# Will this change to a Trainium2 kernel pass its check?

The kernel runs 3 model parts in a row (fnetb, mingru, cerebras) on the 8 cores of one Trainium2 chip. It is written with Tile and Bass and kept as a source tree under src/, which a build step joins into one file. The check builds it, runs it in the instruction-level simulator with the race detector on, and compares the outputs with a reference. The source before the change passes.

## The change

~~~diff
--- a/src/cerebras/intake.py
+++ b/src/cerebras/intake.py
@@ -1,12 +1,12 @@
 from concourse import mybir
 from src.common.flip import gained
-from src.common.tick import wait
+from src.common.tick import wait, waits
 from src.cerebras.config import BIAS, GAIN
 A, IDENTITY = mybir.AluOpType, mybir.ActivationFunctionType.Identity
-def normalize(core, arrived):
+def normalize(core):
     c, (x, rows, st) = core, core.names("row_in", "rows_in", "stat_in")
     for eng in (c.DVE, c.ACT):
-        wait(eng, c.pool, arrived)
+        waits(eng, [c.links.rows.now, c.links.stats.now])
     a = c.act.by(c.ACT.activation(rows[:, 512:768], x[:, 512:768], IDENTITY, bias=st[:, 3:4], scale=st[:, 2:3]))
     d = c.dve.by(c.DVE.tensor_scalar(rows[:, 0:512], x[:, 0:512], st[:, 0:1], st[:, 2:3], op0=A.subtract, op1=A.mult))
     for tick in (c.dve, c.act):
--- a/src/common/exchange.py
+++ b/src/common/exchange.py
@@ -71,15 +71,10 @@
         self.arms(lambda arm, rank: 0, lambda rank: self.core.POOL.nop().then_inc(tick.sem, 1) if rank < 2 else None, settle=False)
         tick.arrives(1)
         return tick.now
-    def fan_out(self, arrived, theirs, mine, await_=()):
-        G, transfer = self.core.POOL, self.transfer
-        def send(arm, rank):
-            to = range(rank, 8, 2) if rank < 2 else ()
-            return sum(transfer(arm, r, arrived, theirs, mine(rank), share_out) for r in to)
-        def landed(rank):
-            for tick in await_:
-                G.wait_ge(tick.sem, 8)
-        return self.arms(send, landed if await_ else None, settle=False)
+    def fan_out(self, arrived, theirs, mine):
+        to = lambda rank: range(rank, 8, 2) if rank < 2 else ()
+        self.arms(lambda arm, rank: sum(self.transfer(arm, r, arrived, theirs, mine(rank), share_out) for r in to(rank)))
+        arrived.arrives(8)
     def swap(self, arrived, theirs, mine):
         send = lambda arm, rank: sum(self.transfer(arm, r, arrived, theirs(rank % 2), mine(r)) for r in (rank, rank ^ 1))
         return self.arms(send, lambda rank: self.core.POOL.wait_ge(arrived.sem, 32))
--- a/src/common/norm.py
+++ b/src/common/norm.py
@@ -6,7 +6,7 @@
 IDENTITY, SQRT = mybir.ActivationFunctionType.Identity, mybir.ActivationFunctionType.Sqrt
 def halves(core):
     return [core.bank[h][:, 0:384] for h in (0, 1)]
-def stats(core, pieces, eps, centred, ready=(), keep=None, of="", quick=False):
+def stats(core, pieces, eps, centred, ready=(), keep=None, of="", quick=False, between=None):
     c, raw = core, core.mem["raw" + of]
     for i in (0, 1):
         if ready:
@@ -20,6 +20,8 @@
     if keep is not None:
         c.holds(c.act, keep)
         c.kept = a
+    if between:
+        between()
     wait(c.DVE, c.dve, v)
     c.holds(c.dve, raw)
     return aggregate(c, raw[:], eps, centred, of, quick)
--- a/src/plan.py
+++ b/src/plan.py
@@ -26,10 +26,11 @@
     first, y, o = [*up, *down, *keys(0, 2), *gates[:1]], sides[:3], sides[3:]
     rows = [lambda: wait(core.SP, *core.table[2].now), *tables, *early_rows, *(row for pair in zip(first, small) for row in pair), *first[len(small) :]]
     rows.insert(rows.index(down[3]), lambda: core.stream.keep(DEEP))
+    rows.insert(rows.index(up[2]), ("first sum sent",))
     deep, shallow = (lambda: core.stream.keep(DEEP)), (lambda: core.stream.keep(DEPTH))
     rows += [*gates[1:3], shallow, *gates[3:], *keys(2, 4), *y, *o, *keys(4, 7), deep, *early(0, 2), *keys(7, 10), *gated[:2], ("steps sent",)]
     rows += [*gated[2:], shallow, *keys(10, 12), ("third sum sent",), *keys(12, 14), *gated_down, deep, *early(2, 8), shallow, *keys(14, 16)]
     rows += [*heads[:3], *later(8, 9), ("block sent",), *heads[3:4], ("rows sent",), *heads[4:6], *later(9, 12), *heads[6:], *later(12, 16)]
-    rows += [*dense[:4], ("mix sent",), *dense[4:5], ("x sent",), *dense[5:]]
+    rows += [*dense[:4], ("mix sent",), *dense[4:7], ("x sent",), *dense[7:]]
     core.stream.list(rows)
 
--- a/src/schedule.py
+++ b/src/schedule.py
@@ -22,7 +22,8 @@
     with c.section("all layers"):
         fnet_layer(c)
         gates_part(c)
-        attention(c, hand_over(c, gated_part(c)))
+        hand_over(c, gated_part(c))
+        attention(c)
         dense_part(c)
     rows = lambda ap, h, g: ap.rearrange("(g h a b) d -> h a g (b d)", g=4, h=2, b=4)[h, :, g : g + 2]
     wide = lambda ap, g: ap.rearrange("g (a b) d -> a g (b d)", b=4)[:, g : g + 2]
@@ -58,6 +59,8 @@
         tokens.add(c, k)
     ready = tokens.evacuate(c)
     sums.send(c, 0, columns.product(c, 1, ready))
+    c.marks["first sum sent"] = c.sum_sent
+    c.stream.pump()
     columns.product(c, 0, ready)
     c.columns.build(0)
     preload(c, F.Sqrt)
@@ -72,9 +75,10 @@
     c.columns.build(1)
     gates.biases(c)
     down.product(c, 0, xt, hid[0])
-def turn_over(c, e, ready, eps, centred, xt, gain, bias=None, keep=None, idle=0, function=None):
+def turn_over(c, e, ready, eps, centred, xt, gain, bias=None, keep=None, idle=0, function=None, flips=""):
     pieces = norm.halves(c)
-    counted = norm.stats(c, pieces, eps, centred, ready, keep, quick=True)
+    counted = norm.stats(c, pieces, eps, centred, ready, keep, quick=True, between=lambda: c.keys.flip(flips[:1]))
+    c.keys.flip(flips[1:])
     warm(c, idle)
     if centred:
         d, a = norm.scale(c, pieces, centred, counted)
@@ -95,7 +99,6 @@
     c.keys.flip("a")
     warm(c, 26)
     flipped = flip(c, mem["xt1"], [(c.dve, norm.diagonal(c, counted))], mem["keep"], mem["diag"], mingru.GAIN)
-    c.keys.flip("dddd")
     ready = sums.share(c, 1, mem["xt1"], flipped)
     send_rows(c, 0, (0, 1), mem["keep"])
     c.holds(c.dve, mem["keep"])
@@ -110,9 +113,9 @@
     c.stream.pump()
     c.late = Late(c.ACT, c.rank_on_act)
     prepared = trail.prepare(c, sided)
-    c.keys.flip("aaaaaa")
+    c.keys.flip("aaaaaadd")
     received = carry.receive(c)
-    c.keys.flip("aaaaaaa")
+    c.keys.flip("aaaaaaaa")
     counts = trail.trail(c, carry.combine(c, received), prepared)
     c.stream.pump()
     product = lambda s: out.product(c, s, "go", 6, lambda f: (c.dve, counts[s, f]), "out_bias")
@@ -123,18 +126,18 @@
     product(0)
 def gated_part(c):
     mem = c.mem
-    c.keys.flip("adada")
+    c.keys.flip("ada")
     summed = sums.receive(c, 2)
     c.stream.pump()
     wait(c.ACT, *c.rows_sent)
-    ready = turn_over(c, 2, summed, mingru.EPS, False, mem["xt0"], mingru.MLP_GAIN, keep=mem["keep"], idle=16, function=F.Silu)
+    ready = turn_over(c, 2, summed, mingru.EPS, False, mem["xt0"], mingru.MLP_GAIN, keep=mem["keep"], idle=8, function=F.Silu, flips="aa")
     counts = gated.up(c, mem["xt0"], ready)
     preload(c, F.Sqrt)
     c.stream.pump()
     sums.send(c, 3, blocks.product(c, 0, counts), s=0)
     c.marks["block sent"] = c.links.pass_on(c.links.block_sent)
     c.stream.pump()
-    c.keys.flip("adadadadadadad")
+    c.keys.flip("adadadadadadada")
     return counts
 def hand_over(c, counts):
     summed = sums.receive(c, 3)
@@ -145,26 +148,26 @@
     wait(c.POOL, c.act, a)
     wait(c.POOL, c.dve, d)
     c.links.fan_out(c.links.rows, c.mem["row_in"][:], lambda h: rows[64 * h : 64 * h + 64])
-    c.marks["rows sent"] = c.links.pass_on(c.links.rows_sent)
-    c.stream.pump()
     counted = norm.stats(c, [rows[:, 0:384], rows[:, 384:768]], cerebras.EPS, True, [(c.act, a), (c.dve, d)], quick=True)
     wait(c.POOL, *counted[1])
-    stat, both = c.mem["stat"][:, 0:4], (c.links.rows, c.links.stats)
-    v = c.links.fan_out(c.links.stats, c.mem["stat_in"][:, 0:4], lambda h: stat[64 * h : 64 * h + 64], both)
+    stat = c.mem["stat"][:, 0:4]
+    c.links.fan_out(c.links.stats, c.mem["stat_in"][:, 0:4], lambda h: stat[64 * h : 64 * h + 64])
+    c.marks["rows sent"] = c.links.pass_on(c.links.rows_sent)
+    c.stream.pump()
     c.holds(c.pool, *c.names("rows", "row_in", "stat", "stat_in"))
     c.holds(c.dve, rows)
-    return v
 def residual(c):
     x_slice, row_in = c.mem["x_slice"], c.mem["row_in"]
+    wait(c.POOL, *c.links.rows.now)
     c.sliced = c.links.swap(c.links.slices, lambda h: x_slice[64 * h : 64 * h + 64, :], lambda r: row_in[:, 192 * (r % 4) : 192 * (r % 4) + 192])
     c.holds(c.pool, row_in, x_slice)
-def attention(c, arrived):
+def attention(c):
     mem = c.mem
     c.stream.pump()
     c.keys.flip("adad")
     assert c.keys.n == BANKS
     c.stream.pump()
-    normalized = intake.normalize(c, arrived)
+    normalized = intake.normalize(c)
     warm(c, 8)
     ready = intake.flip(c, normalized)
     warm(c, 6)
~~~

## Review

The diff rewrites fan_out in src/common/exchange.py so that arms is called without settle=False and without a landed callback, and arrived.arrives(8) follows. This look opens that file to ask what arms does with settle and with its second argument, which semaphores transfer increments, and what the Pool queue waits for.

~~~text
$ cat -n src/common/exchange.py | sed -n '1,80p'
1	from concourse.libnrt import PhysicalAddress
2	from concourse.replica_groups import get_dma_mask_from_physical, logical_to_physical_core_id
3	from src.common.tick import Tick, wait
4	ARMS = 128
5	def route(arm, rank):
6	    there = PhysicalAddress.from_phys(logical_to_physical_core_id(arm.logical - arm.logical % 8 + rank))
7	    return dict(pid=there.pnc, routing_id=there.rid, dma_engine_mask=get_dma_mask_from_physical(arm.pa.phys, there.phys))
8	def engines(to):
9	    return bin(to["dma_engine_mask"]).count("1")
10	def share_out(arm, rank):
11	    to, narrow = route(arm, rank), min(route(arm, r)["dma_engine_mask"] for r in range(8))
12	    if to["dma_engine_mask"] != narrow:
13	        to["dma_engine_mask"] &= ~narrow
14	    assert engines(to) == 8, to
15	    return to
16	class Links:
17	    def __init__(self, core):
18	        tick = lambda name: Tick(core.tc, name, fresh=True)
19	        self.core = core
20	        self.sent, self.lent, self.cast, self.read = (tick(n) for n in ("sent", "lent", "cast", "read"))
21	        self.pair, self.shared = ([tick(f"{n}{e}") for e in range(k)] for n, k in (("pair", 5), ("shared", 3)))
22	        self.ends, self.mix, self.x = (tick(n) for n in ("ends_in", "mix_in", "x_in"))
23	        self.mix_sent, self.x_sent = tick("mix_sent"), tick("x_sent")
24	        self.shares = tick("shares_in")
25	        self.rows, self.stats, self.slices = (tick(n) for n in ("rows_in", "stats_in", "slices_in"))
26	        self.block_sent, self.rows_sent = tick("block_sent"), tick("rows_sent")
27	        self.hello = tick("hello")
28	        self.root = [[tick(f"root{i}{h}") for h in range(2 if i == 1 else 1)] for i in range(3)]
29	        self.reads = dict.fromkeys(range(8), 0)
30	        self.waited = dict.fromkeys(range(8), 0)
31	    def to_pair(self, arrived, read, theirs, mine):
32	        c = self.core
33	        for arm in c.POOL.switch_core_id(n=ARMS):
34	            c.POOL.remote_dma(theirs, mine, arrived.sem, read.sem, **route(arm, arm.logical % 8 ^ 1))
35	        arrived.arrives(16)
36	        read.arrives(16)
37	        return c.pool.by(c.POOL.nop())
38	    def gather(self, arrived, theirs, mine, settle=True, pattern="R p f -> S p R f", read=None):
39	        c, G, read = self.core, self.core.POOL, read or self.cast
40	        G.remote_dma_broadcast_einops(theirs, mine, arrived.sem, read.sem, repeat=pattern)
41	        read.arrives(G.remote_dma_broadcast_local_sem_inc)
42	        arrived.arrives(16)
43	        if settle:
44	            wait(G, *read.now)
45	        c.pool.by(G.nop())
46	    def deal(self, arrived, theirs, mine):
47	        c, G = self.core, self.core.POOL
48	        G.remote_dma_broadcast_einops(theirs, mine, arrived.sem, self.cast.sem, rearrange="R p (S f) -> S p R f")
49	        self.cast.arrives(G.remote_dma_broadcast_local_sem_inc)
50	        arrived.arrives(16)
51	        wait(G, *self.cast.now)
52	        c.pool.by(G.nop())
53	    def arms(self, send, landed=None, settle=True):
54	        c, after = self.core, dict(self.reads)
55	        for arm in c.POOL.switch_core_id(n=ARMS):
56	            rank = arm.logical % 8
57	            after[rank] = self.reads[rank] + send(arm, rank)
58	            if landed:
59	                if settle and after[rank] > self.waited[rank]:
60	                    c.POOL.wait_ge(self.read.sem, after[rank])
61	                landed(rank)
62	        self.reads = after
63	        if landed and settle:
64	            self.waited = dict(after)
65	        return c.pool.by(c.POOL.nop())
66	    def transfer(self, arm, rank, arrived, theirs, mine, by=route):
67	        to = by(arm, rank)
68	        self.core.POOL.remote_dma(theirs, mine, arrived.sem, self.read.sem, **to)
69	        return engines(to)
70	    def pass_on(self, tick):
71	        self.arms(lambda arm, rank: 0, lambda rank: self.core.POOL.nop().then_inc(tick.sem, 1) if rank < 2 else None, settle=False)
72	        tick.arrives(1)
73	        return tick.now
74	    def fan_out(self, arrived, theirs, mine, await_=()):
75	        G, transfer = self.core.POOL, self.transfer
76	        def send(arm, rank):
77	            to = range(rank, 8, 2) if rank < 2 else ()
78	            return sum(transfer(arm, r, arrived, theirs, mine(rank), share_out) for r in to)
79	        def landed(rank):
80	            for tick in await_:
~~~

Lines 53-69 answer: without landed, arms waits for nothing: it runs the sends, adds to reads and counts a Pool nop; transfer passes arrived.sem and read.sem to the copy; the wait on read.sem stands in arms and needs both landed and settle. Hazards: rows, stat, row_in, stat_in released before the copies finish, flips and stream marks reordered. This look, from the diff's hunks, asks what src/schedule.py issues around them.

~~~text
$ cat -n src/schedule.py | sed -n '90,169p'
90	    c.stream.pump()
91	    c.keys.flip("a")
92	    kept = finish.rows(c, norm.stats(c, norm.halves(c), fnetb.EPS, True, summed, quick=True))
93	    c.keys.flip("aaaaaa")
94	    counted = finish.mean_square(c, kept, mingru.EPS)
95	    c.keys.flip("a")
96	    warm(c, 26)
97	    flipped = flip(c, mem["xt1"], [(c.dve, norm.diagonal(c, counted))], mem["keep"], mem["diag"], mingru.GAIN)
98	    c.keys.flip("dddd")
99	    ready = sums.share(c, 1, mem["xt1"], flipped)
100	    send_rows(c, 0, (0, 1), mem["keep"])
101	    c.holds(c.dve, mem["keep"])
102	    c.holds(c.act, mem["keep"])
103	    preload(c, F.Sigmoid)
104	    gates.forget_and_feed(c, mem["xt1"], 0, ready[0])
105	    begun = sides.begin(c, mem["xt1"])
106	    gates.forget_and_feed(c, mem["xt1"], 1, ready[1])
107	    joined = carry.join(c, scan.ends(c))
108	    sided = sides.end(c, mem["xt1"], begun)
109	    carry.exchange(c, joined)
110	    c.stream.pump()
111	    c.late = Late(c.ACT, c.rank_on_act)
112	    prepared = trail.prepare(c, sided)
113	    c.keys.flip("aaaaaa")
114	    received = carry.receive(c)
115	    c.keys.flip("aaaaaaa")
116	    counts = trail.trail(c, carry.combine(c, received), prepared)
117	    c.stream.pump()
118	    product = lambda s: out.product(c, s, "go", 6, lambda f: (c.dve, counts[s, f]), "out_bias")
119	    sums.send(c, 2, product(1))
120	    c.marks["third sum sent"] = c.sum_sent
121	    c.stream.pump()
122	    preload(c, F.Sqrt)
123	    product(0)
124	def gated_part(c):
125	    mem = c.mem
126	    c.keys.flip("adada")
127	    summed = sums.receive(c, 2)
128	    c.stream.pump()
129	    wait(c.ACT, *c.rows_sent)
130	    ready = turn_over(c, 2, summed, mingru.EPS, False, mem["xt0"], mingru.MLP_GAIN, keep=mem["keep"], idle=16, function=F.Silu)
131	    counts = gated.up(c, mem["xt0"], ready)
132	    preload(c, F.Sqrt)
133	    c.stream.pump()
134	    sums.send(c, 3, blocks.product(c, 0, counts), s=0)
135	    c.marks["block sent"] = c.links.pass_on(c.links.block_sent)
136	    c.stream.pump()
137	    c.keys.flip("adadadadadadad")
138	    return counts
139	def hand_over(c, counts):
140	    summed = sums.receive(c, 3)
141	    rows = c.mem["rows"]
142	    a, d = sums.copy(c, 0, rows, [n for _, n in summed])
143	    c.gated = counts
144	    wait(c.POOL, *c.links.cast.now)
145	    wait(c.POOL, c.act, a)
146	    wait(c.POOL, c.dve, d)
147	    c.links.fan_out(c.links.rows, c.mem["row_in"][:], lambda h: rows[64 * h : 64 * h + 64])
148	    c.marks["rows sent"] = c.links.pass_on(c.links.rows_sent)
149	    c.stream.pump()
150	    counted = norm.stats(c, [rows[:, 0:384], rows[:, 384:768]], cerebras.EPS, True, [(c.act, a), (c.dve, d)], quick=True)
151	    wait(c.POOL, *counted[1])
152	    stat, both = c.mem["stat"][:, 0:4], (c.links.rows, c.links.stats)
153	    v = c.links.fan_out(c.links.stats, c.mem["stat_in"][:, 0:4], lambda h: stat[64 * h : 64 * h + 64], both)
154	    c.holds(c.pool, *c.names("rows", "row_in", "stat", "stat_in"))
155	    c.holds(c.dve, rows)
156	    return v
157	def residual(c):
158	    x_slice, row_in = c.mem["x_slice"], c.mem["row_in"]
159	    c.sliced = c.links.swap(c.links.slices, lambda h: x_slice[64 * h : 64 * h + 64, :], lambda r: row_in[:, 192 * (r % 4) : 192 * (r % 4) + 192])
160	    c.holds(c.pool, row_in, x_slice)
161	def attention(c, arrived):
162	    mem = c.mem
163	    c.stream.pump()
164	    c.keys.flip("adad")
165	    assert c.keys.n == BANKS
166	    c.stream.pump()
167	    normalized = intake.normalize(c, arrived)
168	    warm(c, 8)
169	    ready = intake.flip(c, normalized)
~~~

The lines of src/common/exchange.py showed the new fan_out blocks nothing on Pool. The diff also adds a mark in src/plan.py and moves another. This look asks how the stream rows and marks are listed there and in what order.

~~~text
$ cat -n src/plan.py | sed -n '1,40p'
1	from src.cerebras import config as cerebras_config
2	from src.cerebras import plan as cerebras
3	from src.common import columns, consts, shared
4	from src.common.stream import DEEP, DEPTH
5	from src.common.tick import wait
6	from src.fnetb import config as fnetb_config
7	from src.fnetb import plan as fnetb
8	from src.mingru import config as mingru_config
9	from src.mingru import plan as mingru
10	def place(core):
11	    for table in (consts.PLAN, columns.PLAN, shared.PLAN, fnetb.TENSORS, mingru.TENSORS, cerebras.TENSORS):
12	        core.mem.plan(table)
13	    core.columns.list(core.early, fnetb_config.COLUMNS)
14	    core.columns.list(core.small, mingru_config.COLUMNS + cerebras_config.COLUMNS)
15	def stream(core):
16	    ins, values = core.ins, core.mem["values"]
17	    keys = lambda first, last: cerebras.keys(ins, first, last)
18	    early = lambda a, b: cerebras.values(ins, values, a, b, "values, first half")
19	    later = lambda a, b: cerebras.values(ins, values, a, b, "values, second half")
20	    first = (("gain_row", "fnetb_g_b0"), ("bias_row", "fnetb_b_b0"), ("down_bias", "fnetb_b_m0down"))
21	    last = (("out_bias", "mingru_b_o"), ("v_bias", "cerebras_b_v"), ("o_bias", "cerebras_b_o"), ("end_bias", "cerebras_b_down"))
22	    early_rows = core.columns.loads(0) + [lambda v=v: consts.put(core, core.early, *v) for v in first]
23	    small = core.columns.loads(1) + [lambda v=v: consts.put(core, core.last, *v) for v in last]
24	    tables, up, down, gates, sides = fnetb.tables(ins), fnetb.up(ins), fnetb.down(ins), mingru.gates(ins), mingru.sides(ins)
25	    gated, gated_down, heads, dense = mingru.up(ins), mingru.down(ins), cerebras.heads(ins), cerebras.dense(ins)
26	    first, y, o = [*up, *down, *keys(0, 2), *gates[:1]], sides[:3], sides[3:]
27	    rows = [lambda: wait(core.SP, *core.table[2].now), *tables, *early_rows, *(row for pair in zip(first, small) for row in pair), *first[len(small) :]]
28	    rows.insert(rows.index(down[3]), lambda: core.stream.keep(DEEP))
29	    deep, shallow = (lambda: core.stream.keep(DEEP)), (lambda: core.stream.keep(DEPTH))
30	    rows += [*gates[1:3], shallow, *gates[3:], *keys(2, 4), *y, *o, *keys(4, 7), deep, *early(0, 2), *keys(7, 10), *gated[:2], ("steps sent",)]
31	    rows += [*gated[2:], shallow, *keys(10, 12), ("third sum sent",), *keys(12, 14), *gated_down, deep, *early(2, 8), shallow, *keys(14, 16)]
32	    rows += [*heads[:3], *later(8, 9), ("block sent",), *heads[3:4], ("rows sent",), *heads[4:6], *later(9, 12), *heads[6:], *later(12, 16)]
33	    rows += [*dense[:4], ("mix sent",), *dense[4:5], ("x sent",), *dense[5:]]
34	    core.stream.list(rows)
~~~

Line 27 of src/plan.py interleaves first with small, and the diff puts a mark before up[2], so later rows wait for it. Lines 95-137 and 164-165 of src/schedule.py keep the keys total: -4+2+1-2+2+1=0 flips. This look, from core.stream and DEEP at line 4, asks how marks, pump and keep bound the loads.

~~~text
$ cat -n src/common/stream.py | sed -n '1,70p'
1	from src.common.arena import REGION
2	from src.common.tick import Tick, wait, waits
3	UNIT, UNITS, DEPTH, DEEP = 1536, REGION["ring"][1] // 1536, 6, 9
4	RUN = 1536
5	PART = 2048
6	def cut(out, source):
7	    shape = out.shape
8	    n, d = (1, shape[1]) if len(shape) == 2 else shape[1:]
9	    run = RUN if 2 * d > RUN else None
10	    if len(shape) == 2:
11	        k = -(-2 * d // PART)
12	        return [(out[:, i * d // k : (i + 1) * d // k], source[:, i * d // k : (i + 1) * d // k], run) for i in range(k)]
13	    if run:
14	        return [(out[:, i, :], source[:, i, :], run) for i in range(n)]
15	    step = -(-n // -(-2 * n * d // PART))
16	    return [(out[:, i : min(i + step, n), :], source[:, i : min(i + step, n), :], None) for i in range(0, n, step)]
17	class Load:
18	    def __init__(self, name, source, shape, units, at):
19	        self.name, self.source, self.shape, self.units, self.at = name, source, shape, units, at
20	        self.tensor, self.landed, self.freed = None, [], None
21	class Stream:
22	    def __init__(self, core):
23	        self.core, self.ticks = core, [Tick(core.tc, f"load{i}") for i in range(DEEP)]
24	        self.rows, self.loads, self.by_name, self.next, self.head, self.issued = [], [], {}, 0, 0, 0
25	        self.flown, self.depth = [], DEPTH
26	        self.placed = {}
27	    def list(self, rows):
28	        for row in rows:
29	            if callable(row) or len(row) != 4:
30	                self.rows.append(row)
31	                continue
32	            name, source, shape, units = row
33	            if self.head % UNITS + units > UNITS:
34	                self.head += UNITS - self.head % UNITS
35	            load = Load(name, source, shape, units, self.head)
36	            self.head += units
37	            self.rows.append(load)
38	            self.loads.append(load)
39	            self.by_name[name] = load
40	    def keep(self, depth):
41	        self.depth = depth
42	    def pump(self):
43	        while self.next < len(self.rows) and self.write(self.rows[self.next]):
44	            self.next += 1
45	    def write(self, row):
46	        c = self.core
47	        if isinstance(row, Load):
48	            return self.ring_load(row)
49	        if callable(row):
50	            row()
51	            return True
52	        if len(row) == 1:
53	            if row[0] in c.marks:
54	                wait(c.SP, *c.marks[row[0]])
55	            return row[0] in c.marks
56	        if row[4] not in c.free:
57	            return False
58	        self.placed[row[0]] = self.fly(row[3], row[1], row[2], c.free[row[4]])
59	        return True
60	    def fly(self, out, source, tensor, free):
61	        c, raised = self.core, []
62	        for to, piece, run in cut(out, source):
63	            tick = self.ticks[len(self.flown) % DEEP]
64	            if len(self.flown) >= self.depth:
65	                wait(c.SP, *self.flown[-self.depth])
66	            waits(c.SP, free)
67	            self.flown.append((tick, tick.by(c.SP.dma_start(out=to, in_=piece, max_dma_last_dim=run), 16)))
68	            raised.append(self.flown[-1])
69	            c.holds(tick, tensor)
70	        return raised
~~~

Line 153 of src/schedule.py once passed both ticks to the blocking fan_out; no wait on the arrival of rows or stats stands in the new hand_over. This look, from the diff's hunks at lines 22 and 58-79, asks in what order fnet_layer pumps, sends the first sum, and calls turn_over.

~~~text
$ cat -n src/schedule.py | sed -n '14,90p'
14	F = mybir.ActivationFunctionType
15	def run(tc, ins, outs):
16	    c = Core(tc, ins, outs)
17	    plan.place(c)
18	    plan.stream(c)
19	    c.turned, c.keys, c.pairs, c.scanned = [], Keys(c), 0, [0, 0]
20	    c.parts = [[c.nc.dram_tensor(f"gather{i}{h}", [4, 128, 768], BF) for h in (0, 1)] for i in (0, 1)]
21	    c.third = c.nc.dram_tensor("gather2", [128, 1536], BF)
22	    with c.section("all layers"):
23	        fnet_layer(c)
24	        gates_part(c)
25	        attention(c, hand_over(c, gated_part(c)))
26	        dense_part(c)
27	    rows = lambda ap, h, g: ap.rearrange("(g h a b) d -> h a g (b d)", g=4, h=2, b=4)[h, :, g : g + 2]
28	    wide = lambda ap, g: ap.rearrange("g (a b) d -> a g (b d)", b=4)[:, g : g + 2]
29	    stores = [(rows(outs[i][:, :], h, g), wide(part[:, :, :], g)) for i, parts in enumerate(c.parts) for h, part in enumerate(parts) for g in (0, 2)]
30	    for some in (stores, [(outs[2][:, :], c.third[:, :])]):
31	        store(c, some)
32	def store(c, pairs):
33	    for arm in c.tc.SwitchCoreId([mybir.EngineType.SP], n=128):
34	        if arm.logical % 8 == 0:
35	            for out, source in pairs:
36	                c.SP.dma_start(out=out, in_=source)
37	def send_rows(c, i, parities, t):
38	    v = c.links.to_root(c.links.root[i][parities[0]], lambda r: c.parts[i][r % 2][r // 2], t[:], [r for r in range(8) if r % 2 in parities])
39	    c.rows_sent = (c.pool, v)
40	    c.holds(c.pool, t, *(c.parts[i][h] for h in parities))
41	def fnet_layer(c):
42	    consts.load(c)
43	    tables.load(c)
44	    c.stream.pump()
45	    consts.build(c)
46	    c.slots = [slots(c.DVE, c.rank_on_dve), slots(c.ACT, c.rank_on_act)]
47	    c.places = Places(c.DVE, c.rank_on_dve)
48	    blocks.mark_own(c)
49	    c.owned = c.dve.now
50	    warm(c, 36)
51	    c.links.greet(c.table[5].now)
52	    spare(c)
53	    angles.turn(c, 0)
54	    angles.turn(c, 1)
55	    for k in range(8):
56	        if k + 2 < 8:
57	            angles.turn(c, k + 2)
58	        tokens.add(c, k)
59	    ready = tokens.evacuate(c)
60	    sums.send(c, 0, columns.product(c, 1, ready))
61	    columns.product(c, 0, ready)
62	    c.columns.build(0)
63	    preload(c, F.Sqrt)
64	    summed = sums.receive(c, 0)
65	    c.stream.pump()
66	    xt = c.mem["xt0"]
67	    ready = turn_over(c, 0, summed, fnetb.EPS, True, xt, fnetb.GAIN, fnetb.BIAS, idle=12, function=F.Gelu_apprx_tanh)
68	    hid = up.up(c, xt, ready, lambda: (tables.spread_rows(c), prepare.build(c)))
69	    c.stream.pump()
70	    sums.send(c, 1, down.product(c, 1, xt, hid[1]))
71	    preload(c, F.Sqrt)
72	    c.columns.build(1)
73	    gates.biases(c)
74	    down.product(c, 0, xt, hid[0])
75	def turn_over(c, e, ready, eps, centred, xt, gain, bias=None, keep=None, idle=0, function=None):
76	    pieces = norm.halves(c)
77	    counted = norm.stats(c, pieces, eps, centred, ready, keep, quick=True)
78	    warm(c, idle)
79	    if centred:
80	        d, a = norm.scale(c, pieces, centred, counted)
81	        flipped = flip(c, xt, [(c.dve, d), (c.act, a)], c.mem["rows"], c.mem["ident"], gain, bias)
82	    else:
83	        flipped = flip(c, xt, [(c.dve, norm.diagonal(c, counted)), (c.act, c.kept)], keep, c.mem["diag"], gain)
84	    preload(c, function)
85	    warm(c, 12)
86	    return sums.share(c, e, xt, flipped)
87	def gates_part(c):
88	    mem = c.mem
89	    summed = sums.receive(c, 1)
90	    c.stream.pump()
~~~

The diff releases rows, row_in, stat and stat_in on a Pool tick that no longer follows the arrival of rows and stats. This look asks, over all of src/, where these tiles are placed and which lines name the links ticks rows, stats and read.

~~~text
$ grep -rnE '"rows"|row_in|rows_in|stat_in|"stat"|stats\.now|links\.rows|links\.stats|links\.read\b|x_slice|links\.slices|c\.sliced|"first sum|rows_sent|sum_sent' src
src/schedule.py:39:    c.rows_sent = (c.pool, v)
src/schedule.py:81:        flipped = flip(c, xt, [(c.dve, d), (c.act, a)], c.mem["rows"], c.mem["ident"], gain, bias)
src/schedule.py:120:    c.marks["third sum sent"] = c.sum_sent
src/schedule.py:129:    wait(c.ACT, *c.rows_sent)
src/schedule.py:141:    rows = c.mem["rows"]
src/schedule.py:147:    c.links.fan_out(c.links.rows, c.mem["row_in"][:], lambda h: rows[64 * h : 64 * h + 64])
src/schedule.py:148:    c.marks["rows sent"] = c.links.pass_on(c.links.rows_sent)
src/schedule.py:152:    stat, both = c.mem["stat"][:, 0:4], (c.links.rows, c.links.stats)
src/schedule.py:153:    v = c.links.fan_out(c.links.stats, c.mem["stat_in"][:, 0:4], lambda h: stat[64 * h : 64 * h + 64], both)
src/schedule.py:154:    c.holds(c.pool, *c.names("rows", "row_in", "stat", "stat_in"))
src/schedule.py:158:    x_slice, row_in = c.mem["x_slice"], c.mem["row_in"]
src/schedule.py:159:    c.sliced = c.links.swap(c.links.slices, lambda h: x_slice[64 * h : 64 * h + 64, :], lambda r: row_in[:, 192 * (r % 4) : 192 * (r % 4) + 192])
src/schedule.py:160:    c.holds(c.pool, row_in, x_slice)
src/schedule.py:175:    send_rows(c, 1, (0,), mem["rows"])
src/common/sums.py:28:    c.sum_sent = c.pool, c.links.to_pair(c.links.pair[e], c.links.sent, into[:], out[:])
src/common/norm.py:27:    c, st = core, core.mem["stat" + of]
src/common/norm.py:42:    c, st, i = core, core.mem["stat" + of], EPS.index(eps)
src/common/norm.py:54:    c, st = core, core.mem["stat" + of]
src/common/norm.py:59:    c, st = core, core.mem["stat" + of]
src/common/norm.py:62:    c, st, diag = core, core.mem["stat"], core.mem["diag"]
src/common/norm.py:68:    c, st, rows, n = core, core.mem["stat" + of], core.mem["rows" + of], pieces[0].shape[1]
src/common/shared.py:4:    "send": ("act", 12288, (128, 768), BF), "rows": ("act", 13824, (128, 768), BF), "keep": ("act", 15360, (128, 768), BF),
src/common/shared.py:6:    "stat": ("act", 39424, (128, 8), F32), "raw": ("act", 39456, (128, 12), F32), "spare": ("act", 39520, (128, 8), F32),
src/common/exchange.py:25:        self.rows, self.stats, self.slices = (tick(n) for n in ("rows_in", "stats_in", "slices_in"))
src/common/exchange.py:26:        self.block_sent, self.rows_sent = tick("block_sent"), tick("rows_sent")
src/common/exchange.py:100:                c.POOL.nop().then_inc(self.rows_sent.sem, 1)
src/fnetb/finish.py:7:    c, st, V, counts = core, core.mem["stat"], core.DVE, []
src/fnetb/finish.py:20:    c, mem, st = core, core.mem, core.mem["stat"]
src/fnetb/finish.py:25:        ins = c.ACT.activation(mem["rows"][:, at], mem["keep"][:, at], SQUARE, scale=768**-0.5, accum_out=total[:, h : h + 1])
src/fnetb/finish.py:29:    c.holds(c.act, *c.names("rows", "square_sums", "keep"))
src/cerebras/intake.py:7:    c, (x, rows, st) = core, core.names("row_in", "rows_in", "stat_in")
src/cerebras/intake.py:13:        c.holds(tick, *c.names("row_in", "rows_in", "stat_in"))
src/cerebras/intake.py:23:            ins = c.PE.matmul(c.bank[h][:, 64 * i : 64 * i + 64], lhsT=mem["rows_in"][:, at : at + 128], rhs=mem["ident"][0:64, 0:64], start=True, stop=True)
src/cerebras/intake.py:32:    c.holds(c.pe, *c.names("rows_in", "ident"), c.bank[0], c.bank[1])
src/cerebras/widen.py:18:        c.holds(tick, x, rows, mem["stat"])
src/cerebras/plan.py:6:    "row_in": ("act", 16896, (64, 768), BF), "rows_in": ("act", 23040, (64, 768), BF), "stat_in": ("act", 39584, (64, 8), F32),
src/cerebras/plan.py:13:    "x_slice": ("act", 30752, (128, 192), BF), "peak": ("act", 31136, (64, 16), F32), "y_own": ("act", 31200, (128, 192), BF),
src/cerebras/out.py:7:    wait(c.PE, c.pool, c.sliced)
src/cerebras/out.py:8:    c.PE.matmul(out, lhsT=mem["ident"][:], rhs=mem["x_slice"][:], start=True, stop=False)
src/cerebras/out.py:18:    c.holds(c.pe, *c.names("ident", "x_slice", "ones", "o_bias", "all_mix"), c.bank[0])
~~~

The grep placed rows, row_in, rows_in, stat, stat_in and x_slice in region act at lines of src/common/shared.py and src/cerebras/plan.py; stream.py line 55 stops pump at an unset mark. From those lines and the changed keys flips, this look asks what other placements exist, and where class Keys, BANKS and ring_load lie.

~~~text
$ grep -rnE ': \("[a-z]+", [0-9]+, \(|class Keys|BANKS|REGION =|def ring_load|residual\(|pass_on\(c|x sent"' src
src/schedule.py:4:from src.cerebras.keys import BANKS, Keys
src/schedule.py:135:    c.marks["block sent"] = c.links.pass_on(c.links.block_sent)
src/schedule.py:148:    c.marks["rows sent"] = c.links.pass_on(c.links.rows_sent)
src/schedule.py:157:def residual(c):
src/schedule.py:165:    assert c.keys.n == BANKS
src/schedule.py:174:    residual(c)
src/common/arena.py:3:REGION = {"const": (0, 7168), "keys": (7168, 49152), "values": (56320, 49152), "ring": (105472, 67584), "act": (173056, 39744)}
src/common/stream.py:71:    def ring_load(self, load):
src/common/shared.py:3:    "xt0": ("act", 0, (128, 2, 6, 128), BF), "xt1": ("act", 3072, (128, 2, 6, 128), BF), "hidden": ("act", 6144, (128, 12, 256), BF),
src/common/shared.py:4:    "send": ("act", 12288, (128, 768), BF), "rows": ("act", 13824, (128, 768), BF), "keep": ("act", 15360, (128, 768), BF),
src/common/shared.py:6:    "stat": ("act", 39424, (128, 8), F32), "raw": ("act", 39456, (128, 12), F32), "spare": ("act", 39520, (128, 8), F32),
src/common/shared.py:7:    "recv4": ("act", 34656, (128, 768), BF), "own": ("act", 38528, (128, 2, 128), BF),
src/common/shared.py:8:    "square_sums": ("act", 39552, (128, 2), F32), "diag": ("act", 13824, (128, 128), BF),
src/common/consts.py:6:    "ident32": ("const", 0, (128, 128), F32), "ident": ("const", 512, (128, 128), BF), "ones": ("const", 1984, (1, 128), BF), "hello": ("const", 2240, (16, 16), BF),
src/common/consts.py:7:    "eps": ("const", 7008, (128, 2), F32),
src/common/columns.py:6:PLAN = {"cols": ("const", 1024, (128, 112), F32), "vecs0": ("const", 1472, (24, 128), BF), "vecs1": ("const", 1728, (84, 128), BF)}
src/fnetb/plan.py:4:    "cos_t": ("values", 0, (128, 2, 1024), BF), "sin_t": ("values", 4096, (128, 2, 1024), BF), "x_cols": ("values", 8192, (128, 8, 384), BF),
src/fnetb/plan.py:5:    "angles": ("values", 14336, (128, 8, 512), BF), "x_rows": ("values", LATER, (128, 768), BF), "mixed": ("values", LATER + 3072, (128, 3, 512), BF),
src/fnetb/plan.py:7:    "wide": ("values", LATER + 9216, (128, 768), F32), "gain_row": ("act", 23040, (1, 768), BF), "bias_row": ("act", 24576, (1, 768), BF),
src/fnetb/plan.py:8:    "down_bias": ("const", 2304, (1, 768), BF),
src/plan.py:33:    rows += [*dense[:4], ("mix sent",), *dense[4:5], ("x sent",), *dense[5:]]
src/mingru/plan.py:10:    "step_t": ("act", 35680, (12, 128), F32), "steps_t": ("act", 31584, (96, 2, 128), F32), "picked": ("act", 32608, (96, 128), F32), "opened": ("act", 3072, (128, 2, 256), BF),
src/mingru/plan.py:11:    "forget_bias": ("const", 5376, (128, 12), F32), "out_bias": ("const", 3840, (1, 768), BF),
src/cerebras/mix.py:32:    c.marks["mix sent"] = c.links.mix_sent.now
src/cerebras/plan.py:3:    "v_bias": ("const", 5440, (1, 384), BF), "o_bias": ("const", 6208, (1, 192), BF), "ones32": ("const", 6592, (128, 1), F32),
src/cerebras/plan.py:4:    "quarter": ("const", 6624, (128, 192), BF),
src/cerebras/plan.py:5:    "flipped_keys": ("keys", 0, (128, 192, 128), BF), "values": ("values", 0, (128, 48, 512), BF),
src/cerebras/plan.py:6:    "row_in": ("act", 16896, (64, 768), BF), "rows_in": ("act", 23040, (64, 768), BF), "stat_in": ("act", 39584, (64, 8), F32),
src/cerebras/plan.py:7:    "all_mix": ("act", 26112, (128, 8, 192), BF),
src/cerebras/plan.py:8:    "all_x": ("act", 18432, (128, 8, 102), F32), "x_sent": ("act", 29600, (128, 102), F32), "h_t": ("act", 3072, (128, 12, 64), BF), "q_t": ("act", 4608, (128, 192), BF),
src/cerebras/plan.py:9:    "k_t": ("act", 4992, (128, 192), BF), "qk": ("act", 5376, (128, 192), F32), "new_v": ("act", 36608, (64, 384), BF),
src/cerebras/plan.py:10:    "spread": ("act", 37376, (64, 3, 64), BF), "scores": ("act", 0, (128, 192), F32), "weights": ("act", 768, (64, 384), BF),
src/cerebras/plan.py:11:    "fourfold": ("act", 23040, (64, 3, 4, 128), BF), "weights_t": ("act", 34656, (128, 4, 192), BF), "mix_t": ("act", 36192, (128, 192), BF),
src/cerebras/plan.py:12:    "x_own": ("act", 37760, (128, 192), F32), "end_bias": ("act", 30368, (1, 192), BF),
src/cerebras/plan.py:13:    "x_slice": ("act", 30752, (128, 192), BF), "peak": ("act", 31136, (64, 16), F32), "y_own": ("act", 31200, (128, 192), BF),
src/cerebras/plan.py:14:    "wide_rows": ("act", 31584, (128, 1536), BF), "h2_t": ("act", 0, (128, 12, 128), BF), "hidden3": ("act", 3072, (128, 6, 128), BF),
src/cerebras/plan.py:15:    "shares": ("act", 6144, (128, 1536), BF), "came": ("act", 26112, (128, 8, 192), BF),
src/cerebras/scores.py:3:from src.cerebras.keys import BANKS
src/cerebras/scores.py:7:    assert keys.n == BANKS
src/cerebras/out.py:29:    c.marks["x sent"] = c.links.x_sent.now
(42 lines in all)
~~~

Printed placements put step_t at act 35680 and weights_t at 34656 with 4*192*2 bytes, to 36192, so they share bytes. Line 144 of src/schedule.py makes Pool wait on cast, and DVE and ACT no longer wait on Pool after it. From carry.exchange at line 109 this look asks which copy reads step_t and who waits.

~~~text
$ cat -n src/mingru/carry.py | sed -n '1,60p'
1	from concourse import bass, mybir
2	from src.common.tick import wait
3	A = mybir.AluOpType
4	def in_order(core, tile, width):
5	    flat, places = tile[:].rearrange("p s c -> p (s c)"), core.places
6	    return flat[:, bass.ds(places.first[width], width)], flat[:, bass.ds(places.second[width], width)]
7	def join(core, v):
8	    c, V, step = core, core.DVE, core.mem["step"]
9	    first, second = in_order(c, c.mem["last"], 12)
10	    two = lambda ap: ap.rearrange("p (k f) -> p k f", k=2)
11	    wait(V, c.dve, v)
12	    v = c.dve.by(V.tensor_tensor(two(step[:]), two(first), second[:, 6:12].unsqueeze(1).broadcast_to([128, 2, 6]), op=A.mult))
13	    wait(V, c.dve, v)
14	    v = c.dve.by(V.tensor_tensor(step[:, 0:6], step[:, 0:6], second[:, 0:6], op=A.add))
15	    c.holds(c.dve, step, c.mem["last"])
16	    return v
17	def exchange(core, v):
18	    c, mem, bank = core, core.mem, core.bank[0]
19	    wait(c.PE, c.dve, v)
20	    w = c.pe.by(c.PE.transpose(bank[0:12, 0:128], mem["step"][:], mem["ident32"][:]))
21	    wait(c.DVE, c.pe, w)
22	    v = c.dve.by(c.DVE.tensor_copy(mem["step_t"][:], bank[0:12, 0:128]))
23	    c.DVE.memset(mem["joined"][:], 0.0)
24	    c.cleared = c.dve.by(c.DVE.memset(mem["steps_t"][:, 0, :], 0.0))
25	    wait(c.POOL, c.dve, v)
26	    c.links.gather(c.links.ends, mem["steps_t"][:, 1, :], mem["step_t"][:], False, "R p f -> S (R p) f")
27	    c.marks["steps sent"] = c.pool.now
28	    c.holds(c.pe, *c.names("step", "ident32"), bank)
29	    c.holds(c.dve, mem["step_t"])
30	    c.holds(c.pool, mem["step_t"])
31	def receive(core):
32	    c, mem, bank = core, core.mem, core.bank[0]
33	    wait(c.ACT, c.dve, c.cleared)
34	    c.ACT.wait_ge(c.links.ends.sem, c.late.count)
35	    steps = mem["steps_t"][:].rearrange("p s f -> p (s f)")[:, bass.ds(c.late.column, 128)]
36	    wait(c.PE, c.act, c.act.by(c.ACT.copy(mem["picked"][:], steps)))
37	    v = c.pe.by(c.PE.transpose(bank[:, 0:96], mem["picked"][:], mem["ident32"][0:96, 0:96]))
38	    c.holds(c.pe, mem["picked"], mem["ident32"], bank)
39	    c.holds(c.act, mem["steps_t"], mem["picked"])
40	    c.holds(c.dve, mem["steps_t"])
41	    return v
42	def combine(core, received):
43	    c, V, out, joined = core, core.DVE, core.mem["carries"], core.mem["joined"]
44	    steps = c.bank[0][:, 0:72].rearrange("p (g h k) -> p h k g", g=3, h=2)
45	    wait(V, c.pe, received)
46	    for k in (0, 1):
47	        to = joined[:, k, :].rearrange("p (h f g) -> p h f g", h=2, g=4)[:, :, :, 1:4]
48	        v = c.dve.by(V.tensor_copy(to, steps[:, :, 6 * k : 6 * k + 6]))
49	    wait(V, c.dve, v)
50	    v = c.dve.by(V.tensor_tensor_scan(out[:], joined[:, 1, :], joined[:, 0, :], 0.0, op0=A.mult, op1=A.add))
51	    wait(V, c.dve, v)
52	    entering = out[:, bass.ds(c.places.entering, 6, step=4)]
53	    first, second = in_order(c, c.mem["carry"], 6)
54	    ends, _ = in_order(c, c.mem["last"], 12)
55	    V.tensor_copy(first, entering)
56	    v = c.dve.by(V.tensor_tensor(second, entering, ends[:, 6:12], op=A.mult))
57	    wait(V, c.dve, v)
58	    v = c.dve.by(V.tensor_tensor(second, second, ends[:, 0:6], op=A.add))
59	    c.holds(c.dve, out, joined, *c.names("carry", "last"), c.bank[0])
60	    return v
~~~

Lines 25-30 of src/mingru/carry.py and 38-45 of src/common/exchange.py answer: the copy of step_t runs with settle False, counts on cast, and only a bare Pool nop follows it, so the tile's holds do not cover the read. This look asks which lines write weights_t, which wait on cast, and which engines later wait on Pool.

~~~text
$ grep -rnE 'weights_t|cast\.now|wait(s)?\([^)]*c\.pool|recv4|links\.(gather|deal|to_root)|mix_t|\.gather\(|\.deal\(|def (wait|waits|holds|free)|step_t\b|def arrives' src
src/schedule.py:38:    v = c.links.to_root(c.links.root[i][parities[0]], lambda r: c.parts[i][r % 2][r // 2], t[:], [r for r in range(8) if r % 2 in parities])
src/schedule.py:144:    wait(c.POOL, *c.links.cast.now)
src/common/core.py:29:    def holds(self, tick, *tensors):
src/common/stream.py:88:    def free(self, *names):
src/common/shared.py:7:    "recv4": ("act", 34656, (128, 768), BF), "own": ("act", 38528, (128, 2, 128), BF),
src/common/tick.py:9:    def arrives(self, k):
src/common/tick.py:15:def wait(eng, tick, value):
src/common/tick.py:19:def waits(eng, pairs):
src/common/exchange.py:51:        wait(G, *self.cast.now)
src/mingru/plan.py:10:    "step_t": ("act", 35680, (12, 128), F32), "steps_t": ("act", 31584, (96, 2, 128), F32), "picked": ("act", 32608, (96, 128), F32), "opened": ("act", 3072, (128, 2, 256), BF),
src/mingru/blocks.py:27:    c.dve.by(c.DVE.tensor_tensor(mem["keep"][:], mem["send"][:], mem["recv4"][:], op=ADD))
src/mingru/blocks.py:28:    c.holds(c.dve, *c.names("keep", "send", "recv4"))
src/mingru/carry.py:22:    v = c.dve.by(c.DVE.tensor_copy(mem["step_t"][:], bank[0:12, 0:128]))
src/mingru/carry.py:26:    c.links.gather(c.links.ends, mem["steps_t"][:, 1, :], mem["step_t"][:], False, "R p f -> S (R p) f")
src/mingru/carry.py:29:    c.holds(c.dve, mem["step_t"])
src/mingru/carry.py:30:    c.holds(c.pool, mem["step_t"])
src/cerebras/mix.py:18:                lhsT, rhs = mem["values"][:, q, 128 * s : 128 * s + 128], mem["weights_t"][:, s, 4 * q : 4 * q + 4]
src/cerebras/mix.py:22:    v = c.dve.by(c.DVE.tensor_copy(mem["mix_t"][:], out[:, 0:192]))
src/cerebras/mix.py:23:    c.holds(c.pe, *c.names("new_v", "spread", "values", "weights_t"), out)
src/cerebras/mix.py:24:    c.holds(c.dve, mem["mix_t"], out)
src/cerebras/mix.py:31:    c.links.gather(c.links.mix, mem["all_mix"][:], mem["mix_t"][:], settle=False, read=c.links.mix_sent)
src/cerebras/mix.py:33:    c.holds(c.pool, mem["mix_t"], mem["all_mix"])
src/cerebras/intake.py:9:        wait(eng, c.pool, arrived)
src/cerebras/plan.py:11:    "fourfold": ("act", 23040, (64, 3, 4, 128), BF), "weights_t": ("act", 34656, (128, 4, 192), BF), "mix_t": ("act", 36192, (128, 192), BF),
src/cerebras/dense.py:51:    c.links.deal(c.links.shares, c.mem["came"][:], out[:])
src/cerebras/finish.py:9:    c.links.to_root(c.links.root[2][0], lambda r: gather[:, 192 * r : 192 * r + 192], mem["y_own"][:])
src/cerebras/weights.py:45:        out = mem["weights_t"][:, 2 * half : 2 * half + 2, :]
src/cerebras/weights.py:48:    c.holds(c.dve, *c.names("weights_t", "quarter"), c.bank[0], c.bank[3])
src/cerebras/out.py:7:    wait(c.PE, c.pool, c.sliced)
src/cerebras/out.py:28:    c.links.gather(c.links.x, mem["all_x"][:], x[:], read=c.links.x_sent)
~~~

The grep shows cast waited on at schedule.py:144 and exchange.py:51, intake.py:9 as the DVE and ACT wait on Pool behind line 144, weights_t released by DVE at weights.py:48, and recv4 on the same bytes. From line 161, this look asks what attention and dense_part issue before weights_t and where pair 4 is sent.

~~~text
$ cat -n src/schedule.py | sed -n '161,215p'
161	def attention(c, arrived):
162	    mem = c.mem
163	    c.stream.pump()
164	    c.keys.flip("adad")
165	    assert c.keys.n == BANKS
166	    c.stream.pump()
167	    normalized = intake.normalize(c, arrived)
168	    warm(c, 8)
169	    ready = intake.flip(c, normalized)
170	    warm(c, 6)
171	    q = heads.query(c, ready)
172	    preload(c, F.Exp)
173	    multiplied = scores.multiply(c, q, heads.key(c, ready))
174	    residual(c)
175	    send_rows(c, 1, (0,), mem["rows"])
176	    scored = scores.cached(c, c.keys, q)
177	    new = scores.new(c, multiplied)
178	    c.stream.pump()
179	    d, a, spread = weights.rows(c, scored, new)
180	    v = heads.value(c)
181	    ready = weights.columns(c, d, a)
182	    mixed = mix.whole(c, ready, spread, v)
183	    preload(c, F.Sqrt)
184	    mix.exchange(c, mixed)
185	    c.stream.pump()
186	def dense_part(c):
187	    output.exchange(c, output.project(c))
188	    c.stream.pump()
189	    c.holds(c.pool, *c.parts[0], c.parts[1][0])
190	    a, d = sums.send(c, 4, blocks.product(c, 1, c.gated))
191	    c.second_read = [(c.act, a), (c.dve, d)]
192	    c.stream.pump()
193	    warm(c, 40)
194	    ready = widen.flip(c, widen.normalize(c))
195	    preload(c, F.Gelu_apprx_tanh)
196	    blocks.second(c)
197	    wait(c.POOL, *c.dve.now)
198	    send_rows(c, 1, (1,), c.mem["keep"])
199	    warm(c, 12)
200	    dense.exchange(c, dense.shares(c, ready))
201	    c.holds(c.pool, c.parts[1][1])
202	    warm(c, 30)
203	    last.finish(c, dense.total(c), c.third)
~~~

Lines 179-191 of src/schedule.py answer: weights.columns at 181 precedes pair 4 at 190, so weights_t takes the bytes of step_t before recv4 does; residual at 174 waits only on Pool's side. From the grep's weights.py:45, this look asks which engine writes weights_t and which waits stand before that write.

~~~text
$ cat -n src/cerebras/weights.py | sed -n '1,52p'
1	from concourse import mybir
2	from src.common import softmax
3	from src.common.tick import wait
4	from src.cerebras.config import SCALE
5	A = mybir.AluOpType
6	COPY = mybir.ActivationFunctionType.Copy
7	def rows(core, scored, new):
8	    c, mem, peak = core, core.mem, core.mem["peak"]
9	    wait(c.PE, c.dve, scored)
10	    for i in range(3):
11	        lhsT = mem["scores"][:].rearrange("p (b h) -> p h b", h=3)[:, i]
12	        ins = c.PE.transpose(c.bank[3][0:64, 128 * i : 128 * i + 128], lhsT, mem["ident32"][:])
13	    v = c.pe.by(ins)
14	    ready = [(c.pe, v), (c.pe, new)]
15	    r = softmax.exponentials(c, c.bank[3][0:64, 0:384], c.bank[2][0:64, 0:3], mem["weights"], peak, ready, SCALE)
16	    wait(c.DVE, c.dve, r)
17	    wait(c.ACT, c.dve, r)
18	    out, source = mem["fourfold"], mem["weights"][:].rearrange("p (i s n) -> p i s n", i=3, s=4)
19	    for i in range(3):
20	        to = out[:, i].rearrange("p s (f n) -> p s f n", f=4)
21	        inp = source[:, i].unsqueeze(2).broadcast_to([64, 4, 4, 32])
22	        if i == 2:
23	            a = c.act.by(c.ACT.activation(to, inp, COPY, scale=peak[:, 6 + i : 7 + i]))
24	        else:
25	            d = c.dve.by(c.DVE.tensor_scalar(to, inp, peak[:, 6 + i : 7 + i], None, op0=A.mult))
26	    w = c.dve.by(c.DVE.tensor_tensor(peak[:, 12:15], peak[:, 9:12], peak[:, 6:9], op=A.mult))
27	    wait(c.DVE, c.dve, w)
28	    for i in range(3):
29	        s = c.dve.by(c.DVE.tensor_scalar(mem["spread"][:, i, :], mem["ident"][0:64, 0:64], peak[:, 12 + i : 13 + i], None, op0=A.mult))
30	    c.holds(c.pe, *c.names("scores", "ident32"), c.bank[3])
31	    c.holds(c.act, mem["weights"], peak, out, c.bank[3])
32	    c.holds(c.dve, mem["weights"], peak, out, *c.names("spread", "ident"), c.bank[2], c.bank[3])
33	    return d, a, s
34	def columns(core, d, a):
35	    c, mem, counts = core, core.mem, []
36	    wait(c.PE, c.dve, d)
37	    wait(c.PE, c.act, a)
38	    mask = mem["quarter"][:].unsqueeze(1).broadcast_to([128, 2, 192])
39	    for half, bank in enumerate((c.bank[0], c.bank[3])):
40	        for s in (0, 1):
41	            for i in range(3):
42	                to = bank[:, 192 * s : 192 * s + 192].rearrange("p (b h) -> p h b", h=3)[:, i]
43	                ins = c.PE.matmul(to, lhsT=mem["fourfold"][:, i, 2 * half + s, :], rhs=mem["ident"][0:64, 0:64], start=True, stop=True)
44	        wait(c.DVE, c.pe, c.pe.by(ins))
45	        out = mem["weights_t"][:, 2 * half : 2 * half + 2, :]
46	        counts.append(c.dve.by(c.DVE.tensor_tensor(out, bank[:, 0:384].rearrange("p (s f) -> p s f", s=2), mask, op=A.mult)))
47	    c.holds(c.pe, *c.names("fourfold", "ident"), c.bank[0], c.bank[3])
48	    c.holds(c.dve, *c.names("weights_t", "quarter"), c.bank[0], c.bank[3])
49	    return counts
~~~

Lines 36-46 of src/cerebras/weights.py answer: PE waits on DVE and ACT counts and DVE on PE's before DVE writes weights_t; no line there waits on Pool. From line 148's pass_on and the grep's exchange.py:100, this look asks whether another send settles cast before DVE goes on, and when ranks above 1 raise rows_sent.

~~~text
$ cat -n src/common/exchange.py | sed -n '81,150p'
81	                G.wait_ge(tick.sem, 8)
82	        return self.arms(send, landed if await_ else None, settle=False)
83	    def swap(self, arrived, theirs, mine):
84	        send = lambda arm, rank: sum(self.transfer(arm, r, arrived, theirs(rank % 2), mine(r)) for r in (rank, rank ^ 1))
85	        return self.arms(send, lambda rank: self.core.POOL.wait_ge(arrived.sem, 32))
86	    def to_root(self, arrived, theirs, mine, ranks=range(8)):
87	        G, count = self.core.POOL, 12 * len(ranks)
88	        send = lambda arm, rank: self.transfer(arm, 0, arrived, theirs(rank), mine) if rank in ranks else 0
89	        return self.arms(send, lambda rank: G.wait_ge(arrived.sem, count) if rank == 0 else None)
90	    def greet(self, after):
91	        c, t = self.core, self.core.mem["hello"]
92	        v = c.dve.by(c.DVE.memset(t[:, 0:8], 0.0))
93	        wait(c.POOL, c.dve, v)
94	        wait(c.POOL, *after)
95	        send = lambda arm, rank: self.transfer(arm, rank ^ 1, self.hello, t[:, 8:16], t[:, 0:8])
96	        def landed(rank):
97	            c.POOL.wait_ge(self.hello.sem, 16)
98	            if rank >= 2:
99	                c.POOL.nop().then_inc(self.block_sent.sem, 1)
100	                c.POOL.nop().then_inc(self.rows_sent.sem, 1)
101	        self.arms(send, landed)
102	        c.holds(c.dve, t)
103	        c.holds(c.pool, t)
~~~

Lines 96-100 of src/common/exchange.py answer: ranks from 2 raise rows_sent in greet, so that mark orders nothing late there; lines 81-103 show no settling of cast. Open: sums.share, Late's count, ring_load and Keys.flip were not read, and the effect of the moved x sent mark was not followed. The remaining question is whether the check reports step_t against weights_t on ranks above 1.

## Verdict

1. The change removes Pool's blocking wait in fan_out and lets DVE and ACT wait directly on rows and stats in intake.normalize; marks and key flips also move.
2. carry.py:26 gathers step_t with settle False. Its read completes on cast; the nop behind carry.py:30's hold does not show completion.
3. step_t begins at act 35680 with 128*4 bytes, ending at 36192. weights_t covers 34656 to 34656+4*192*2=36192. DVE writes it at weights.py:45-46, before pair 4 refills recv4 (schedule.py:181, 190).
4. Before: Pool waited on cast (schedule.py:144), then counted a nop after both fan_outs; intake.py:9 made DVE and ACT wait on it. So DVE's write followed the read.
5. Now rows and stats come from ranks 0 and 1. On ranks 2 to 7 they show the roots' Pool progress, not the local cast wait. weights.py waits on PE, ACT and DVE; residual's Pool wait holds Pool alone; rows_sent rises in greet there (exchange.py:98-100).
6. Weighed less: arrivals of row_in and stat_in are covered by both waits; swap settles reads of rows and stat before c.sliced (exchange.py:57-60, 83-85). The flips sum to zero, but Keys.flip, ring_load and the moved marks stay open for deadlock.
7. Late's count and sums.share were not read; a rank-dependent count likely leaves some copies unacknowledged. The likely result is a race between the copy of step_t and the DVE write.

Forecast: data race.

## The check

~~~text
tile_stack_fnetb_mingru_cerebras.py: 52 modules, 1818 lines
E   concourse.bass_interp.WorkerRaceCondition: Worker process crashed during simulation: 3 (exit code 1), 4 (exit code 1), 5 (exit code 1), 6 (exit code 1), 7 (exit code 1), 8 (exit code 1)
E   Worker 3 raised bass_rust.RaceCondition: Single-core race (core 2)
E   WRITE(timed_kernel/weights_t_169) without proper synchronization with prior op READ(timed_kernel/step_t_142) that updates cast to 16, but this WRITE only waited on cast >= 0. The prior op reads the source of core 2's remote-DMA group 6: 8 of 8 directions arrived; core 2 semaphore 137: arrival value 2, this WRITE is ordered after 16; core 4 semaphore 137: arrival value 14, this WRITE is ordered after 0; core 7 semaphore 137: arrival value 14, this WRITE is ordered after 0; core 3 semaphore 137: arrival value 14, this WRITE is ordered after 16; core 6 semaphore 137: arrival value 14, this WRITE is ordered after 0; core 1 semaphore 137: arrival value 14, this WRITE is ordered after 0; core 5 semaphore 137: arrival value 16, this WRITE is ordered after 0; core 0 semaphore 137: arrival value 14, this WRITE is ordered after 0 (semaphore values counted in increments since the start of the program).
E   Prior Instruction I-3586 :  PL RemoteDMABroadcastHostgenTriggerAnt wait:S[dve]>=69 out=[dt.float32@timed_kernel/steps_t_143_set+128:[[256, 96], [1, 128]]] in=[dt.float32@timed_kernel/step_t_142_set:[[128, 12], [1, 128]]] contiguous_bytes=512 remote_sem=137 remote_sem_name=ends_in local_sem_update=SyncUpdate(sync_type='semaphore', id=127, ant_name='cast', update_mode='sem-add-imm', update_value=16, update_reg=None) src_stride_d=0 src_stride_i=262144 src_stride_j=0 dst_stride_s=3145728 dst_stride_i=262144 dst_stride_j=0 dim_i=12 dim_j=1 dst_shared=False cce=0 cce_dtype=0 replica_group_size=8 port_peer_only=False  layer=timed_kernel
E   Current Instruction I-7505 : DVE TensorTensor wait:S[pe]>=128 out=[dt.bfloat16@timed_kernel/weights_t_169_set+384:[[768, 128], [1, 384]]] in=[dt.float32@bank3_set:[[512, 128], [1, 384]], dt.bfloat16@timed_kernel/quarter_151_set:[[192, 128], [0, 2], [1, 192]]] op=AluOpType.mult  update:S[dve]++1 layer=timed_kernel
E   Prior READ AP: PhysicalAccessPattern(ap=[[128, 12], [1, 128]], offset=0, dtype=dt.float32, dynamic_ap_info=None, memref='timed_kernel/step_t_142', memsetref='timed_kernel/step_t_142_set', shape_register=None, bass_ap=None)
E   Current WRITE AP: PhysicalAccessPattern(ap=[[768, 128], [1, 384]], offset=384, dtype=dt.bfloat16, dynamic_ap_info=None, memref='timed_kernel/weights_t_169', memsetref='timed_kernel/weights_t_169_set', shape_register=None, bass_ap=None)
E   Shadow view of prior READ:723
E   Shadow view of current WRITE:1748
E   Prior Instruction Traceback:
E     File "test_sim_stack_fnetb_mingru_cerebras.py", line 1161, in test_tile_stack_fnetb_mingru_cerebras
E       _rtest()
E     File "test_sim_stack_fnetb_mingru_cerebras.py", line 867, in test_tile_stack_fnetb_mingru_cerebras
E       _ret = tile_stack_fnetb_mingru_cerebras_kernel(tc, ins, outs)
E     File "src/main.py:17, in tile_stack_fnetb_mingru_cerebras_kernel
E       schedule__run(tc, ins, outs)
E     File "src/schedule.py:24, in schedule__run
E       schedule__gates_part(c)
E     File "src/schedule.py:112, in schedule__gates_part
E       mingru_carry__exchange(c, joined)
E     File "src/mingru/carry.py:26, in mingru_carry__exchange
E       c.links.gather(c.links.ends, mem["steps_t"][:, 1, :], mem["step_t"][:], False, "R p f -> S (R p) f")
E     File "src/common/exchange.py:40, in gather
E       G.remote_dma_broadcast_einops(theirs, mine, arrived.sem, read.sem, repeat=pattern)
E     File "concourse/bass.py", line 830, in remote_dma_broadcast_einops
E   Current Instruction Traceback:
E     File "test_sim_stack_fnetb_mingru_cerebras.py", line 1161, in test_tile_stack_fnetb_mingru_cerebras
E       _rtest()
E     File "test_sim_stack_fnetb_mingru_cerebras.py", line 867, in test_tile_stack_fnetb_mingru_cerebras
E       _ret = tile_stack_fnetb_mingru_cerebras_kernel(tc, ins, outs)
E     File "src/main.py:17, in tile_stack_fnetb_mingru_cerebras_kernel
E       schedule__run(tc, ins, outs)
E     File "src/schedule.py:26, in schedule__run
E       schedule__attention(c)
E     File "src/schedule.py:184, in schedule__attention
E       ready = cerebras_weights__columns(c, d, a)
E     File "src/cerebras/weights.py:46, in cerebras_weights__columns
E       counts.append(c.dve.by(c.DVE.tensor_tensor(out, bank[:, 0:384].rearrange("p (s f) -> p s f", s=2), mask, op=cerebras_weights__A.mult)))
E   caused by RuntimeError: in instruction I-7505: OpDebugInfo(OpDebugInfoData { op_name: None, tensorizer_id: None, filename: Some("tile_stack_fnetb_mingru_cerebras.py"), lineno: Some(951), bass_funcname: Some("cerebras_weights__columns"), kernel_name: Some("test_tile_stack_fnetb_mingru_cerebras:timed_kernel"), 
E   (The other workers' errors are in this exception's `raised`, and on stderr.)
1 failed
~~~

## Finding the cause

The verdict's run reported WorkerRaceCondition: core 2's DVE write of weights_t has waited on cast for 0 of the 16 that end the read of step_t. The other workers' errors are stated to be elsewhere. This look asks whether check.log holds further pairs of accesses on the other cores.

~~~text
$ grep -rnE 'without proper synchronization|Race|waited on|Deadlock' check.log
33:bass_rust.RaceCondition: Single-core race (core 7)
97:bass_rust.RaceCondition: Single-core race (core 3)
161:bass_rust.RaceCondition: Single-core race (core 5)
225:bass_rust.RaceCondition: Single-core race (core 4)
289:bass_rust.RaceCondition: Single-core race (core 6)
353:bass_rust.RaceCondition: Single-core race (core 2)
413:E   concourse.bass_interp.WorkerRaceCondition: Worker process crashed during simulation: 3 (exit code 1), 4 (exit code 1), 5 (exit code 1), 6 (exit code 1), 7 (exit code 1), 8 (exit code 1)
414:E   Worker 3 raised bass_rust.RaceCondition: Single-core race (core 2)
415:E   WRITE(timed_kernel/weights_t_169) without proper synchronization with prior op READ(timed_kernel/step_t_142) that updates cast to 16, but this WRITE only waited on cast >= 0. The prior op reads the source of core 2's remote-DMA group 6: 8 of 8 directions arrived; core 2 semaphore 137: arrival value 2, this WRIT
~~~

The race on core 2 lies between weights_t and step_t, and the old guard was a wait on Pool's count. From the imports wait and waits in the changed src/cerebras/intake.py, this look asks what src/common/tick.py does with a tick's now and whether a Pool count can join the list.

~~~text
$ cat -n src/common/tick.py | sed -n '1,30p'
1	class Tick:
2	    def __init__(self, tc, name, fresh=False):
3	        self.sem = tc.alloc_semaphore(name, fresh=fresh)
4	        self.name, self.n, self.base, self.seen = name, 0, 0, {}
5	    def by(self, ins, k=1):
6	        ins.then_inc(self.sem, k)
7	        self.n += k
8	        return self.n
9	    def arrives(self, k):
10	        self.n += k
11	        return self.n
12	    @property
13	    def now(self):
14	        return self, self.n
15	def wait(eng, tick, value):
16	    if value > max(tick.base, tick.seen.get(id(eng), 0)):
17	        eng.wait_ge(tick.sem, value - tick.base)
18	        tick.seen[id(eng)] = value
19	def waits(eng, pairs):
20	    for tick, value in pairs:
21	        wait(eng, tick, value)
~~~

Line 9 of the changed intake.py waits on rows and stats alone. This look asks how the patched lines of src/cerebras/intake.py now stand, and which engines write the normalized rows after those waits.

~~~text
$ cat -n src/cerebras/intake.py | sed -n '1,34p'
1	from concourse import mybir
2	from src.common.flip import gained
3	from src.common.tick import wait, waits
4	from src.cerebras.config import BIAS, GAIN
5	A, IDENTITY = mybir.AluOpType, mybir.ActivationFunctionType.Identity
6	def normalize(core):
7	    c, (x, rows, st) = core, core.names("row_in", "rows_in", "stat_in")
8	    for eng in (c.DVE, c.ACT):
9	        waits(eng, [c.links.rows.now, c.links.stats.now])
10	    a = c.act.by(c.ACT.activation(rows[:, 512:768], x[:, 512:768], IDENTITY, bias=st[:, 3:4], scale=st[:, 2:3]))
11	    d = c.dve.by(c.DVE.tensor_scalar(rows[:, 0:512], x[:, 0:512], st[:, 0:1], st[:, 2:3], op0=A.subtract, op1=A.mult))
12	    for tick in (c.dve, c.act):
13	        c.holds(tick, *c.names("row_in", "rows_in", "stat_in"))
14	    return d, a
15	def flip(core, counts):
16	    c, mem, ready = core, core.mem, {}
17	    wait(c.PE, c.dve, counts[0])
18	    wait(c.PE, c.act, counts[1])
19	    flipped = []
20	    for h in (0, 1):
21	        for i in range(3):
22	            at = 128 * (3 * h + i)
23	            ins = c.PE.matmul(c.bank[h][:, 64 * i : 64 * i + 64], lhsT=mem["rows_in"][:, at : at + 128], rhs=mem["ident"][0:64, 0:64], start=True, stop=True)
24	        flipped.append(c.pe.by(ins))
25	    for h, eng, tick in ((0, c.DVE, c.dve), (1, c.ACT, c.act)):
26	        wait(eng, c.pe, flipped[h])
27	        for i in range(3):
28	            for j in (3 * h + i, 6 + 3 * h + i):
29	                ins = gained(c, h, mem["h_t"][:, j, :], c.bank[h][:, 64 * i : 64 * i + 64], c.columns.col(GAIN, j), c.columns.col(BIAS, j))
30	                ready[j] = (tick, tick.by(ins))
31	        c.holds(tick, mem["h_t"], c.bank[h], mem["cols"])
32	    c.holds(c.pe, *c.names("rows_in", "ident"), c.bank[0], c.bank[1])
33	    return {j: ready[j] for i in range(3) for j in (i, 6 + i, 3 + i, 9 + i)}
~~~

tick.py lines 13-19 answer: now gives a tick and its count, so Pool's can join the list; intake.py line 9 waits on rows and stats only; check.log reports a RaceCondition on each of cores 2 to 7, and its printed lines name the pair for core 2. The question is whether DVE and ACT waiting on Pool's count after its sends cures these races.

On core 2 the DVE write of weights_t (weights.py:46) is not ordered after the remote broadcast's read of step_t (carry.py:26), whose completion raises cast to 16; the write is ordered after cast >= 0. The two tiles share act bytes 35680 to 36192. Pool waits on cast in hand_over, but the change to intake.py line 9 made DVE and ACT wait on rows_in and stats_in instead of on a later Pool count. Those arrivals come from ranks 0 and 1, so on other cores they say nothing of the local Pool's wait. Adding Pool's current count to the list restores the order; the last counted Pool nop then follows the sends and pass_on, and no wait of Pool on rows_in or stats_in stands before that nop.

~~~diff
--- a/src/cerebras/intake.py
+++ b/src/cerebras/intake.py
@@ -6,7 +6,7 @@
 def normalize(core):
     c, (x, rows, st) = core, core.names("row_in", "rows_in", "stat_in")
     for eng in (c.DVE, c.ACT):
-        waits(eng, [c.links.rows.now, c.links.stats.now])
+        waits(eng, [c.pool.now, c.links.rows.now, c.links.stats.now])
     a = c.act.by(c.ACT.activation(rows[:, 512:768], x[:, 512:768], IDENTITY, bias=st[:, 3:4], scale=st[:, 2:3]))
     d = c.dve.by(c.DVE.tensor_scalar(rows[:, 0:512], x[:, 0:512], st[:, 0:1], st[:, 2:3], op0=A.subtract, op1=A.mult))
     for tick in (c.dve, c.act):
~~~

The race between weights_t and step_t should disappear on all cores, since DVE now waits on a Pool count behind the wait on cast. The kernel likely passes; a later race, if any remains, would likely concern Pool no longer waiting for stats_in.

~~~text
tile_stack_fnetb_mingru_cerebras.py: 52 modules, 1818 lines
Relative error of output 0 in the simulator: 3.646e-03
Relative error of output 1 in the simulator: 6.632e-03
Relative error of output 2 in the simulator: 7.648e-03
1 passed
~~~

## Why

In src/mingru/carry.py, line 26 broadcasts step_t without settling; the end of its read raises cast. weights_t covers step_t's act bytes, 35680 to 36192, and DVE writes it at src/cerebras/weights.py:46. Pool waits on cast in hand_over. The change to src/cerebras/intake.py replaced the DVE and ACT wait on a later Pool count with waits on rows_in and stats_in, raised by copies from ranks 0 and 1. The changed kernel raised RaceCondition on cores 2 to 7; the printed message, core 2's, names this pair and cast >= 0. Adding c.pool.now to that list passed; as both engines wait on Pool again, the runs do not isolate DVE's share.

In these runs, the check passed where DVE waited, before writing weights_t, on a Pool count behind the local cast wait; core 2 raced where arrivals replaced that count.

Read before the verdict: src/common/exchange.py:1-80, src/schedule.py:90-169, src/plan.py:1-40, src/common/stream.py:1-70, src/schedule.py:14-90, src/mingru/carry.py:1-60, src/schedule.py:161-215, src/cerebras/weights.py:1-52, src/common/exchange.py:81-150.
